# Will this change to a Trainium2 kernel pass its check?

The kernel runs 3 model parts in a row (sdxl, openelm, qwen317) on the 8 cores of one Trainium2 chip. It is written with Tile and Bass and kept as a source tree under src/, which a build step joins into one file. The check builds it, runs it in the instruction-level simulator with the race detector on, and compares the outputs with a reference. The source before the change passes.

## The change

~~~diff
--- a/src/sdxl/oproj.py
+++ b/src/sdxl/oproj.py
@@ -9,11 +9,11 @@
 def row_banks(k):
     return [k.bank("row", [P, 320])[:] for _ in range(2)]
 def own_rows_table(k):
-    table = np.zeros((64, 2, P), np.float32)
-    for j, b, i in np.ndindex(2, 2, 32):
-        table[32 * j + i, b, 64 * j + 32 * b + i] = 1
-    table = k.nc.inline_tensor(table.reshape(64, 2 * P), name="s_own_rows_table")
-    k.nc.gpsimd.dma_start(out=k.tile("s_own_rows")[0:64, :, :].rearrange("p b q -> p (b q)"), in_=table[:, :])
+    table = np.zeros((P, 2, 2, P), np.float32)
+    for j, c, b, i in np.ndindex(2, 2, 2, 32):
+        table[32 * (2 * j + c) + i, b, c, 64 * j + 32 * b + i] = 1
+    table = k.nc.inline_tensor(table.reshape(P, 4 * P), name="s_own_rows_table")
+    k.nc.gpsimd.dma_start(out=k.tile("s_own_rows")[:].rearrange("p b c q -> p (b c q)"), in_=table[:, :])
 def begin(k):
     outs, x = row_banks(k), k.tile("s_xown")
     own = lambda n, j: x[0:64, j * cfg.SPLIT : (j + 1) * cfg.SPLIT]
@@ -22,7 +22,7 @@
 def self_out(k, outs):
     nc, got, place, x1 = k.nc, k.tile("s_op_all"), k.tile("s_own_rows"), k.tile("s_x1")
     for c, out in enumerate(outs):
-        chain(nc, out, ((place[0:64, r % 2, :], got[0:64, r, c * 320 : (c + 1) * 320]) for r in range(8)), first=False)
+        chain(nc, out, ((place[:, r % 2, c, :], got[:, r, :]) for r in range(8)), first=False)
     h2, h2T = k.tile("s_h2"), k.tile("s_h2T")
     layer_norm_pair(k, halves(h2), outs, cfg.EPS, "s_ln2", lambda: warm(k, 3), lambda: warm(k, 6))
     for out, ps in zip(halves(x1), outs):
--- a/src/sdxl/plan.py
+++ b/src/sdxl/plan.py
@@ -46,9 +46,9 @@
     region("s_rec", [10], F32, "s_attn", "s_attn"),
     region("s_mix", [2, 320], BF16, "s_attn", "s_attn"),
     region("s_mixT", [2, 3, 128], BF16, "s_attn", "s_attn"),
-    region("s_op", [2, 2, 640], BF16, "s_attn", "s_oproj"),
-    region("s_op_all", [8, 640], BF16, "start", "s_oproj"),
-    region("s_own_rows", [2, 128], BF16, "start", "s_oproj"),
+    region("s_op", [4, 2, 320], BF16, "s_attn", "s_oproj"),
+    region("s_op_all", [8, 320], BF16, "start", "s_oproj"),
+    region("s_own_rows", [2, 2, 128], BF16, "start", "s_oproj"),
     region("s_memT", [16, 128], BF16, "s_attn", "s_ckv"),
     region("s_ckv", [2, 160], BF16, "s_ckv", "s_cq"),
     region("s_ckv_all", [8, 2, 160], BF16, "start", "s_cattn"),
--- a/src/sdxl/selfattn.py
+++ b/src/sdxl/selfattn.py
@@ -44,7 +44,7 @@
     for c in range(4):
         out = k.bank("mm", [P, 320])
         chain(k.nc, out[:], ((mT[:, kt, :], w[:, kt, c * 320 : (c + 1) * 320]) for kt in range(3)))
-        k.copy("av"[c % 2], op[:, c // 2, par, c % 2 * 320 : c % 2 * 320 + 320], out[:])
+        k.copy("av"[c % 2], op[:, c, par, :], out[:])
 def attend(k):
     ckv.prepare(k)
     vectors.turn(k)
@@ -54,7 +54,7 @@
     for n in range(len(PAIRS) + 2):
         if n < len(PAIRS):
             scores(k, n)
-            warm(k, (5, 3, 1, 0, 0)[n])
+            warm(k, (5, 3, 2, 1, 1)[n])
         if 0 <= n - 1 < len(PAIRS):
             turn(k, 2 * n - 2)
             turn(k, 2 * n - 1)
@@ -67,5 +67,5 @@
             partial(k, 0)
     partial(k, 1)
     src = k.tile("s_op")[:].rearrange("p j r c -> p (j r) c")
-    k.exchange.scatter("s_op_all", src, "R (S q) a c -> S (a q) R c", dst=k.tile("s_op_all")[0:64, :, :], hold="sent")
+    k.exchange.scatter("s_op_all", src, "R (S q) a c -> S (a q) R c", hold="sent")
 
~~~

## Review

The diff changes self-attention's partial output tile s_op, the gathered tile s_op_all and the table s_own_rows. This look starts from the hunks in src/sdxl/selfattn.py: how are s_op, par, the warm calls and the scatter with hold set up around the changed lines?

~~~text
$ cat -n src/sdxl/selfattn.py | sed -n '1,75p'
1	from src.common import vectors
2	from src.common.core import ACT, ALU, BF16, P, X
3	from src.common.linear import chain
4	from src.common.order import warm
5	from src.sdxl import ckv
6	from src.sdxl import config as cfg
7	from src.sdxl.qkv import keys, values
8	PAIRS = [((0, 0), (0, 1)), ((0, 2), (0, 3)), ((0, 4), (1, 4)), ((1, 0), (1, 1)), ((1, 2), (1, 3))]
9	LAST = {2: 0, 4: 1}
10	def scores(k, n):
11	    nc, banks = k.nc, [k.bank("mm", [P, 512]) for _ in range(2)]
12	    for half, kv in enumerate(("s_kv", "s_kv_peer")):
13	        for s, (par, h) in zip(banks, PAIRS[n]):
14	            m, rows = h // 2, slice(h % 2 * 64, h % 2 * 64 + 64)
15	            q = k.tile("s_QT")[rows, m, par:256:2]
16	            nc.tensor.matmul(s[:, half * 256 : half * 256 + 256], q, keys(k.tile(kv))[rows, m, :], start=True, stop=True)
17	    for i, s in enumerate(banks):
18	        u = 2 * n + i
19	        nmax = k.tile("s_nmax")[:, u : u + 1]
20	        nc.vector.tensor_reduce(out=nmax, in_=s[:], axis=X, op=ALU.max, negate=True)
21	        nc.scalar.activation(k.tile(f"s_P{u % 4}")[:], s[:], ACT.Exp, bias=nmax, scale=1.0)
22	def turn(k, u):
23	    p, pT, ps = k.tile(f"s_P{u % 4}"), k.tile(f"s_PT{u % 4}"), k.bank("tr", [P, 4, P], BF16)
24	    for kt in range(4):
25	        k.nc.tensor.transpose(ps[:, kt, :], p[:, kt * P : (kt + 1) * P], k.ident[:])
26	    k.copy("va"[u % 2], pT[:], ps[:])
27	def mix(k, u, outs):
28	    par, h = PAIRS[u // 2][u % 2]
29	    pT = k.tile(f"s_PT{u % 4}")
30	    for kt in range(4):
31	        V = values(k.tile("s_kv" if kt < 2 else "s_kv_peer"))
32	        k.nc.tensor.matmul(outs[par][:, h, :], pT[:, kt, :], V[:, kt % 2, h, :], start=kt == 0, stop=kt == 3)
33	def finish(k, par, outs):
34	    r = k.tile("s_rec")[:, par * 5 : par * 5 + 5]
35	    out = k.tile("s_mix")[:, par, :].rearrange("p (h e) -> p h e", e=64)
36	    k.nc.vector.reciprocal(r, outs[par][:, :, 64])
37	    k.nc.vector.tensor_mul(out, outs[par][:, :, 0:64], r.unsqueeze(2).to_broadcast([P, 5, 64]))
38	def partial(k, par):
39	    mix, mT, op, w = k.tile("s_mix"), k.tile("s_mixT")[:, par], k.tile("s_op"), k.tile("s_wo")
40	    ps = k.bank("tr", [P, 3, P], BF16)
41	    for kt, at in enumerate((0, 128, 192)):
42	        k.nc.tensor.transpose(ps[:, kt, :], mix[:, par, at : at + P], k.ident[:])
43	    k.nc.vector.tensor_copy(mT, ps[:])
44	    for c in range(4):
45	        out = k.bank("mm", [P, 320])
46	        chain(k.nc, out[:], ((mT[:, kt, :], w[:, kt, c * 320 : (c + 1) * 320]) for kt in range(3)))
47	        k.copy("av"[c % 2], op[:, c // 2, par, c % 2 * 320 : c % 2 * 320 + 320], out[:])
48	def attend(k):
49	    ckv.prepare(k)
50	    vectors.turn(k)
51	    for load in k.later:
52	        load()
53	    outs = [k.bank("acc", [P, 5, 65]) for _ in range(2)]
54	    for n in range(len(PAIRS) + 2):
55	        if n < len(PAIRS):
56	            scores(k, n)
57	            warm(k, (5, 3, 1, 0, 0)[n])
58	        if 0 <= n - 1 < len(PAIRS):
59	            turn(k, 2 * n - 2)
60	            turn(k, 2 * n - 1)
61	        if n >= 2:
62	            mix(k, 2 * n - 4, outs)
63	            mix(k, 2 * n - 3, outs)
64	            if n - 2 in LAST:
65	                finish(k, LAST[n - 2], outs)
66	        if n == len(PAIRS):
67	            partial(k, 0)
68	    partial(k, 1)
69	    src = k.tile("s_op")[:].rearrange("p j r c -> p (j r) c")
70	    k.exchange.scatter("s_op_all", src, "R (S q) a c -> S (a q) R c", dst=k.tile("s_op_all")[0:64, :, :], hold="sent")
~~~

Lines 54-57 and 69-70 show warm called in the first five of the loop's seven steps and s_op scattered with dst limited to 64 partitions and hold set to "sent". The import on line 4 points to src/common/order.py: what does warm issue, and on which memory?

~~~text
$ cat -n src/common/order.py | sed -n '1,60p'
1	from concourse import mybir
2	from src.common.core import P
3	class Filler:
4	    def __init__(self):
5	        self.queue = []
6	    def add(self, work):
7	        self.queue.append(work)
8	    def take(self, units):
9	        while units > 0 and self.queue:
10	            try:
11	                next(self.queue[0])
12	                units -= 1
13	            except StopIteration:
14	                self.queue.pop(0)
15	    def drain(self):
16	        self.take(10**6)
17	def warm(k, count, cols=512):
18	    ps = k.bank("warm", [P, 512])
19	    for _ in range(count):
20	        k.nc.tensor.matmul(ps[:, 0:cols], k.ident[:], k.zeros[:, 0:cols], start=True, stop=True)
21	def after(tc, later, earlier, reason):
22	    info = mybir.DependencyInfo(mybir.DependencyClass.Sync, mybir.DependencyReason.DATA)
23	    tc.add_manual_dep(later, earlier.name, info, reason=reason)
~~~

Lines 17-20 of order.py show warm taking a bank named "warm" even for count 0 and overwriting it with matmuls of ident and zeros. From the changed scatter call: where are scatter, its dst and hold parameters, and other calls of it?

~~~text
$ grep -rnE 'scatter\(|hold|dst=|Exchange\(|"s_op_all"|"s_op"|s_own_rows|own_rows_table|"warm"' src
src/sdxl/selfattn.py:39:    mix, mT, op, w = k.tile("s_mix"), k.tile("s_mixT")[:, par], k.tile("s_op"), k.tile("s_wo")
src/sdxl/selfattn.py:69:    src = k.tile("s_op")[:].rearrange("p j r c -> p (j r) c")
src/sdxl/selfattn.py:70:    k.exchange.scatter("s_op_all", src, "R (S q) a c -> S (a q) R c", dst=k.tile("s_op_all")[0:64, :, :], hold="sent")
src/sdxl/ckv.py:18:    k.exchange.gather("s_ckv_all", own[:].rearrange("p t c -> p (t c)"), "R p c -> S p R c", dst=k.tile("s_ckv_all")[:].rearrange("p r t c -> p r (t c)"), hold="sent")
src/sdxl/plan.py:49:    region("s_op", [2, 2, 640], BF16, "s_attn", "s_oproj"),
src/sdxl/plan.py:50:    region("s_op_all", [8, 640], BF16, "start", "s_oproj"),
src/sdxl/plan.py:51:    region("s_own_rows", [2, 128], BF16, "start", "s_oproj"),
src/sdxl/ffn.py:24:        k.exchange.gather(f"s_h3T_all{par}", own[:].rearrange("p k n -> p (k n)"), "R p c -> S p R c", hold="arrived" if par == 1 else None)
src/sdxl/ffn.py:44:    k.exchange.scatter(f"s_part_all{par}", part[:].rearrange("p j h c -> p (j h) c"), "R (S q) a c -> S (a q) R c", hold="arrived" if par == 1 else None)
src/sdxl/oproj.py:11:def own_rows_table(k):
src/sdxl/oproj.py:15:    table = k.nc.inline_tensor(table.reshape(64, 2 * P), name="s_own_rows_table")
src/sdxl/oproj.py:16:    k.nc.gpsimd.dma_start(out=k.tile("s_own_rows")[0:64, :, :].rearrange("p b q -> p (b q)"), in_=table[:, :])
src/sdxl/oproj.py:23:    nc, got, place, x1 = k.nc, k.tile("s_op_all"), k.tile("s_own_rows"), k.tile("s_x1")
src/qwen317/inputs.py:26:    k.exchange.gather("q_hT_all", hT[:].rearrange("p n q -> p (n q)"), "R p c -> S p R c", hold="arrived")
src/qwen317/ffn.py:18:    k.exchange.scatter("q_part_all", src, "R (S q) j c -> S (j q) R c")
src/schedule.py:41:    k.exchange.open(["s_kv_peer", "s_op_all", "s_ckv_all"], held=3)
src/schedule.py:43:    oproj.own_rows_table(k)
src/schedule.py:145:        k.exchange, k.filler, k.sems = Exchange(k), Filler(), Sems(k)
src/common/order.py:18:    ps = k.bank("warm", [P, 512])
src/common/exchange.py:21:    def _broadcast(self, name, src, dst, hold=None, **form):
src/common/exchange.py:22:        dst, local = self.k.tile(name)[:] if dst is None else dst, self.local.pop() if hold else None
src/common/exchange.py:24:        self._wait(name, inc, local, self.k.nc.gpsimd.remote_dma_broadcast_local_sem_inc, src, dst, hold)
src/common/exchange.py:25:    def _wait(self, name, inc, local, local_inc, src, dst, hold):
src/common/exchange.py:26:        if hold:
src/common/exchange.py:28:        self.cc.wait_inc(self.sems[name], inc, acquire=[dst], block_collective=hold == "arrived")
src/common/exchange.py:29:    def gather(self, name, src, pattern, dst=None, hold=None):
src/common/exchange.py:30:        return self._broadcast(name, src, dst, hold, repeat=pattern)
src/common/exchange.py:31:    def scatter(self, name, src, pattern, dst=None, hold=None):
src/common/exchange.py:32:        return self._broadcast(name, src, dst, hold, rearrange=pattern)
src/openelm/attn.py:52:    k.exchange.gather("o_h2T_all", hT[:].rearrange("p m c -> p (m c)"), "R p c -> S p R c", hold="arrived")
src/openelm/ffn.py:26:    k.exchange.scatter(f"o_part_all{half}", part[:], "R (S q) j c -> S (j q) R c", dst=k.tile(f"o_part_all{half}")[0:64, :, :], hold="arrived" if half == 0 else None)
src/openelm/qkv.py:33:    k.exchange.gather("o_kvT_all", kvT[:, 0:96], "R p c -> S p R c", hold="arrived")
~~~

Scatter lies in src/common/exchange.py, and its dst parameter becomes the acquired region in the wait of line 28; line 22 takes the full tile when dst is missing. This look reads that file: how does inc come about?

~~~text
$ cat -n src/common/exchange.py | sed -n '1,45p'
1	from concourse import mybir
2	from concourse.replica_groups import get_cc_xor_peer_info
3	from src.common.core import CORES
4	GROUPS = [list(range(CORES))]
5	class Exchange:
6	    def __init__(self, k):
7	        self.k, self.block, self.cc, self.sems = k, None, None, {}
8	    def zero(self, names):
9	        for n in names:
10	            self.k.nc.gpsimd.memset(self.k.tile(n)[:], 0.0)
11	    def open(self, names, held):
12	        self.close()
13	        tiles = [self.k.tile(n) for n in names]
14	        self.block = self.k.tc.collective(replica_groups=GROUPS, shared_outs=[t[:] for t in tiles], sems=len(names) + held)
15	        self.cc = self.block.__enter__()
16	        self.sems, self.local = dict(zip(names, self.cc.sems)), list(self.cc.sems[len(names) :])
17	    def close(self):
18	        if self.block is not None:
19	            self.block.__exit__(None, None, None)
20	            self.block = None
21	    def _broadcast(self, name, src, dst, hold=None, **form):
22	        dst, local = self.k.tile(name)[:] if dst is None else dst, self.local.pop() if hold else None
23	        inc = self.cc.remote_dma_broadcast_einops(dst, src, remote_sem=self.sems[name], local_sem=local, **form)
24	        self._wait(name, inc, local, self.k.nc.gpsimd.remote_dma_broadcast_local_sem_inc, src, dst, hold)
25	    def _wait(self, name, inc, local, local_inc, src, dst, hold):
26	        if hold:
27	            self.sent = self.cc.wait_inc(local, local_inc, acquire_for_writing=[src], block_collective=True)
28	        self.cc.wait_inc(self.sems[name], inc, acquire=[dst], block_collective=hold == "arrived")
29	    def gather(self, name, src, pattern, dst=None, hold=None):
30	        return self._broadcast(name, src, dst, hold, repeat=pattern)
31	    def scatter(self, name, src, pattern, dst=None, hold=None):
32	        return self._broadcast(name, src, dst, hold, rearrange=pattern)
33	    def swap(self, name, src):
34	        dst, sem, local = self.k.tile(name)[:], self.sems[name], self.local.pop()
35	        for arm in self.k.tc.SwitchCoreId([mybir.EngineType.Pool], n=128):
36	            peer = get_cc_xor_peer_info(arm.logical, 1)
37	            engines = bin(peer.peer_dma_mask).count("1")
38	            self.cc.remote_dma(dst, src, remote_sem=sem, local_sem=local, pid=peer.peer_pid, routing_id=peer.peer_routing_id, dma_engine_mask=peer.peer_dma_mask)
39	        self._wait(name, engines, local, engines, src, dst, "arrived")
40	    def to_first(self, name, src):
41	        dst, sem = self.k.tile(name), self.sems[name]
42	        for arm in self.k.tc.SwitchCoreId([mybir.EngineType.Pool], n=128):
43	            rank = arm.logical % CORES
44	            if rank:
45	                peer = get_cc_xor_peer_info(arm.logical, rank)
~~~

The grep that listed scatter calls also printed src/schedule.py lines 41, 43 and 145, with open, own_rows_table and the Exchange constructor. This look reads around them: where does own_rows_table stand against the exchange opening and k.later, and where are bank names set up?

~~~text
$ cat -n src/schedule.py | sed -n '18,80p'
18	from src.qwen317 import plan as q_plan
19	from src.sdxl import ckv, crossattn, ffn, ln1, load, oproj, qkv, selfattn
20	from src.sdxl import config as cfg
21	from src.sdxl.plan import REGIONS
22	LOADS = [
23	    "s_wk", "s_wv", "s_wq", "s_mem", "s_wckv", "s_wo",
24	    *[f"s_w{n}{j}" for n in ("cq", "co", "gate", "up", "down") for j in range(2)],
25	    "o_wq0", "o_wq1", "o_wkv", "o_wo0", "o_wo1", *[f"o_w{n}{c}" for n in ("gate", "up", "down") for c in range(2)],
26	    *[f"q_wgate{j}" for j in range(6)], *[f"q_wup{j}" for j in range(6)], "q_wdown0", "q_wdown1",
27	]
28	LAST = ["s_y_all0", "o_y_all0", "o_y_all1", "q_y_all"]
29	def at(k, stage):
30	    k.arena.now = AT[stage]
31	    k.stream.pump()
32	def resume(k, stage):
33	    k.stream.gate(k.exchange.sent)
34	    at(k, stage)
35	def sdxl(k):
36	    k.pid, k.pool_pid = k.nc.sync.partition_id(), k.nc.gpsimd.partition_id()
37	    load.x_tiles(k)
38	    load.columns(k)
39	    consts.early(k, cfg.EPS)
40	    qkv.prepare(k)
41	    k.exchange.open(["s_kv_peer", "s_op_all", "s_ckv_all"], held=3)
42	    o_load.halves(k)
43	    oproj.own_rows_table(k)
44	    small = vectors.load(k) + load.own_rows(k) + consts.late(k) + q_load.row_weights(k)
45	    k.later = o_load.rope_inputs(k) + o_load.mask_inputs(k) + o_load.gains(k)
46	    k.nc.gpsimd.tensor_copy(k.tile("s_cols32")[:], k.tile("s_cols")[:])
47	    k.stream.pump(until="s_wq")
48	    k.stream.small = small
49	    k.arena.set_banks(tr=(0, 1, 6, 7), warm=(5,))
50	    at(k, "s_ln1")
51	    k.stream.flush()
52	    warm(k, 16)
53	    ln1.run(k)
54	    at(k, "s_qkv")
55	    k.arena.set_banks(tr=(0, 1), mm=(2, 3, 4, 5), acc=(6, 7), stat=(7,), row=(2, 3, 4, 5), wide_row=(2, 4), warm=(6,))
56	    qkv.run(k)
57	    k.arena.now = AT["s_attn"]
58	    load.pad(k)
59	    resume(k, "s_attn")
60	    selfattn.attend(k)
61	    k.arena.now = AT["s_ckv"]
62	    ckv.project(k)
63	    x1 = oproj.begin(k)
64	    o_load.rope(k)
65	    o_load.mask(k)
66	    warm(k, 8)
67	    resume(k, "s_oproj")
68	    oproj.self_out(k, x1)
69	    k.exchange.open(["s_h3T_all1", "s_h3T_all0", "s_part_all1"], held=2)
70	    at(k, "s_cq")
71	    ffn.prepare(k)
72	    crossattn.queries(k)
73	    at(k, "s_cattn")
74	    crossattn.attend(k)
75	    at(k, "s_co")
76	    oproj.cross_out(k)
77	    at(k, "s_ln3")
78	    ffn.norm_and_gather(k)
79	    resume(k, "s_ffn1")
80	    k.arena.set_banks(tr=(0, 1), mm=(4, 5, 2, 3), wide=(6,), stat=(7,), warm=(7,))
~~~

Scatter's inc comes from remote_dma_broadcast_einops, whose use of the extra group is not shown. Schedule line 41 opens before line 43's table. Line 55 gives warm bank 6 and acc banks 6 and 7. The hazards are warm at n=3 and 4 overwriting acc, the s_op_all bytes, stale op reads and the send order. Where are bank and set_banks defined, and who takes acc?

~~~text
$ grep -rnE 'def bank|set_banks|bank\("acc"|def region|def copy|self\.banks|\.turns|"s_h2"|exchange\.zero|def zero|class Arena' src
src/sdxl/selfattn.py:53:    outs = [k.bank("acc", [P, 5, 65]) for _ in range(2)]
src/sdxl/crossattn.py:33:    nc, pcT, V, ps = k.nc, k.tile("s_PcT"), k.tile("s_Vc"), k.bank("acc", [P, 5, 65])
src/sdxl/plan.py:4:def region(name, shape, dtype, first, last, load=None):
src/sdxl/plan.py:60:    region("s_h2", [640], BF16, "s_oproj", "s_oproj"),
src/sdxl/oproj.py:26:    h2, h2T = k.tile("s_h2"), k.tile("s_h2T")
src/schedule.py:49:    k.arena.set_banks(tr=(0, 1, 6, 7), warm=(5,))
src/schedule.py:55:    k.arena.set_banks(tr=(0, 1), mm=(2, 3, 4, 5), acc=(6, 7), stat=(7,), row=(2, 3, 4, 5), wide_row=(2, 4), warm=(6,))
src/schedule.py:80:    k.arena.set_banks(tr=(0, 1), mm=(4, 5, 2, 3), wide=(6,), stat=(7,), warm=(7,))
src/schedule.py:85:    k.arena.set_banks(tr=(0, 1), mm=(2, 3, 6), bg=(4, 5), wide=(6, 3), acc=(7,), stat=(7,), warm=(7,))
src/schedule.py:102:    k.exchange.zero(["s_y_all1"])
src/schedule.py:111:    k.exchange.zero(LAST)
src/schedule.py:127:    k.arena.set_banks(tr=(0, 1), mm=(2, 3, 6, 7), bg=(4, 5), wide=(0, 1), warm=(4,))
src/common/arena.py:39:class Arena:
src/common/arena.py:42:        self.banks, self.turn = {}, {}
src/common/arena.py:49:    def set_banks(self, **groups):
src/common/arena.py:50:        self.banks, self.turn = groups, dict.fromkeys(groups, 0)
src/common/arena.py:51:    def bank(self, group, shape, dtype=mybir.dt.float32):
src/common/arena.py:52:        choice = self.banks[group]
src/common/core.py:17:    def bank(self, group, shape, dtype=F32):
src/common/core.py:19:    def copy(self, engine, out, in_):
src/common/consts.py:12:def copy(k, out, in_, engine=None):
src/common/exchange.py:8:    def zero(self, names):
src/openelm/attn.py:23:    outs = k.bank("acc", [P, 3, 65])
~~~

The matches put set_banks and bank in src/common/arena.py lines 49-52; the acc bank is taken in selfattn.py line 53 before crossattn line 33 in SDXL. Which of banks 6 and 7 does each outs entry get, and does each bank call create a separate tensor?

~~~text
$ cat -n src/common/arena.py | sed -n '1,75p'
1	from concourse import mybir
2	from src.common.stages import ORDER
3	SBUF_BYTES = 191 * 1024
4	BANKS = 8
5	BANK_BYTES = 2048
6	SIZES = {mybir.dt.float32: 4, mybir.dt.bfloat16: 2}
7	class Region:
8	    def __init__(self, name, shape, dtype, first, last, load=None):
9	        self.name, self.shape, self.dtype, self.first, self.last, self.offset = name, shape, dtype, first, last, None
10	        self.load = first if load is None else load
11	        size = SIZES[dtype]
12	        for n in shape[1:]:
13	            size *= n
14	        self.bytes = -(-size // 32) * 32
15	    def meets(self, other):
16	        return self.first <= other.last and other.first <= self.last
17	WEIGHTS = [(1, 1), (1, 0.5), (0.5, 0.5), (2, 1), (1, 2), (0, 1), (1, 0), (0.25, 0.5), (0.5, 1)]
18	def pack(regions, capacity=SBUF_BYTES):
19	    for n, (a, b) in enumerate(WEIGHTS):
20	        try:
21	            return place(sorted(regions, key=lambda r: -(r.bytes**a) * (r.last - r.first + 1) ** b), capacity)
22	        except MemoryError as e:
23	            if n == len(WEIGHTS) - 1:
24	                raise e
25	def place(regions, capacity):
26	    placed = []
27	    for r in regions:
28	        busy = sorted((o.offset, o.offset + o.bytes) for o in placed if o.meets(r))
29	        at = 0
30	        for lo, hi in busy:
31	            if at + r.bytes <= lo:
32	                break
33	            at = max(at, hi)
34	        if at + r.bytes > capacity:
35	            raise MemoryError(f"no room for {r.name} ({r.bytes} bytes, stages {r.first} to {r.last}) at {at}")
36	        r.offset = at
37	        placed.append(r)
38	    return {r.name: r for r in regions}
39	class Arena:
40	    def __init__(self, sbuf, psum, regions):
41	        self.sbuf, self.psum, self.regions, self.now, self.serial = sbuf, psum, pack(regions), 0, 0
42	        self.banks, self.turn = {}, {}
43	    def check(self, name):
44	        r = self.regions[name]
45	        assert r.first <= self.now <= r.last, f"{name} is planned for {ORDER[r.first]} to {ORDER[r.last]}, not {ORDER[self.now]}"
46	    def tile(self, name):
47	        r = self.regions[name]
48	        return self.sbuf.tile(list(r.shape), r.dtype, name=name, offset=r.offset)
49	    def set_banks(self, **groups):
50	        self.banks, self.turn = groups, dict.fromkeys(groups, 0)
51	    def bank(self, group, shape, dtype=mybir.dt.float32):
52	        choice = self.banks[group]
53	        first = choice[self.turn[group] % len(choice)]
54	        self.turn[group] += 1
55	        self.serial += 1
56	        return self.psum.tile(list(shape), dtype, name=f"{group}_{self.serial}", offset=first * BANK_BYTES)
~~~

Lines 49-56 restart turns and make a new psum tile at a fixed offset per call; with acc at (6, 7), outs[0] lands in bank 6, the bank of warm, while mix fills it from n=2. How does the Tile library treat two overlapping tiles at one offset: error, wait or silent reuse?

~~~text
$ grep -rnE '[Oo]verlap.*(tile|live|alloc|offset|slot)|released|(stale|another).*(tile|tensor|owner)|manual.*offset|offset: .*None|[Dd]eadlock' lib/concourse
(library or docs, not printed)
~~~

The search matched lines of tile_scheduler.py between 119 and 146; the treatment of tiles at one offset was not shown. What do the doc pages say of placed tiles, slots and a later tile at an occupied place?

~~~text
$ grep -rnE 'offset=|same (slot|offset|address|place|bytes)|overlap|slot.*(wait|release)|releas.*(tile|slot)|[Dd]eadlock' docs
(library or docs, not printed)
~~~

The matches name docs/trainium-docs/programming-models/02-tile.md lines 48-61, where tiles placed by hand may overlap and first writes gain waits. The full rule was cut there. Does the first write of a later tile wait for reads that come later in the program, and what follows if it does?

~~~text
$ cat -n docs/trainium-docs/programming-models/02-tile.md | sed -n '44,75p'
(library or docs, not printed)
~~~

Line 48 answers: the first write of a tile placed by hand is held back until every tile already written on those bytes is past its last use, so warm of n=3 must wait for finish(0) at n=4, which needs later PE matmuls of mix. Does Tile keep program order on one engine, or may it move the parked warm behind those?

~~~text
$ grep -rnE 'program order|reorder|out of order|in order|manual_schedule|priorit|parked|last use|tile_follow' docs/trainium-docs/programming-models/02-tile.md
(library or docs, not printed)
~~~

Line 110 says the default scheduler lets each idle engine take the ready instruction of best priority and keeps dependencies, not the written order; line 184 says a manual_schedule region keeps the written order on each engine that it lists, or on every engine if it has no list. Which one covers attend: does src/ use manual_schedule, and for which engines?

~~~text
$ grep -rnE 'manual_schedule|issue_after|tile_critical|TileContext\(|reuse_waits|psum_pool|tile_pool|sbuf_pool|sdxl\(k\)' src
src/schedule.py:35:def sdxl(k):
src/schedule.py:141:    with tc.sbuf_pool(name="arena", bufs=1) as sbuf, tc.psum_pool(name="banks", bufs=1) as psum, tc.manual_schedule():
src/schedule.py:146:        sdxl(k)
src/common/stream.py:17:        with k.tc.tile_critical(name=f"load_{name}", done={(sem, 16 * len(pieces)): [tile]}) as section:
src/common/pipeline.py:11:    with k.tc.tile_critical(name="mlp_hidden", done=done):
src/common/pipeline.py:36:    with k.tc.tile_critical(name="mlp_down", done=done):
~~~

The last result shows src/schedule.py line 141 opens manual_schedule with no engine list before sdxl(k) at line 146, so every engine keeps written order. That decides the warm hazard: PE cannot pass the parked warm of n=3. Packing of the resized regions and descriptor limits of the wider scatter stay open. Does the build stop on this cycle?

## Verdict

1. The change regroups the columns of s_op into 4 chunks of 320, widens the use of s_op_all and s_own_rows from partitions 0:64 to all 128, and raises warm from (5, 3, 1, 0, 0) to (5, 3, 2, 1, 1).
2. Layout: with the unchanged pattern and the new shape of s_op, chunk 2j+c, parity r and row q arrive at partition 32(2j+c)+16r+q. The table's row 32(2j+c)+i, with i = 16r+q, matches. Without dst, exchange.py line 22 takes the full tile, which line 28 acquires. Values should come out right on these lines.
3. Open: whether pack in arena.py places the resized regions without a new wait, and whether the broadcast accepts the new shape. Both weigh less.
4. Banks: schedule.py line 55 gives acc (6, 7) and warm (6,). arena.py lines 50-54 start at turn 0, and the grep for acc shows no earlier SDXL use, so outs[0] is in bank 6.
5. Before: mix first writes outs[0] at n=2 (selfattn.py line 62), after the loop's last warm matmul. Counts 0 at n=3 and 4 wrote nothing.
6. Now: warm at n=3 writes a new tile on bank 6. By 02-tile.md line 48 it waits for the last use of outs[0], which is finish(0) at n=4 (LAST, lines 64-65). That needs the matmuls of mix at n=3 and n=4, written after this warm on the same tensor engine.
7. The region of schedule.py line 141 holds all engines in written order. Warm waits for finish, finish for mix, mix for warm: a cycle, likely reported by the build.

Forecast: deadlock.

## The check

~~~text
tile_stack_sdxl_openelm_qwen317.py: 37 modules, 1468 lines
E   concourse.bass_interp.DeadlockException: Deadlock detected!
E   Tile warm_42_670 (needed by I-671, InstMatmult from src/common/order.py:20) is waiting for a slot of tag 'offset=12288 bytes=2048 bufs=1 align_bytes=32' of pool 'banks' (bufs=1); all of that tag's slots are held by acc_25_574.
E   Tile s_wco0_871 (needed by I-3715, InstRemoteWaitInc from src/common/stream.py:17) is waiting for a slot of tag 'offset=70400 bytes=12800 bufs=1 align_bytes=32' of pool 'arena' (bufs=1); live tiles on the bytes of that tag's free slots: s_PT1_618, s_PT2_638, s_PT3_645, s_kv_peer_134, s_wo_503.
E   If the tiles on a line above must be live at the same time, raise bufs= for their tag or give some of them another tag.
E   If tiles on the same bytes must be live at the same time, give one of them other bytes, for example with offset= or a larger ring window.
Core 0 deadlocked waiting for tile slot warm_42_670 (space=PSUM, bytes=262144, tag=Some("offset=12288 bytes=2048 bufs=1 align_bytes=32_banks_98")) in I-671
Core 0 deadlocked waiting for tile slot s_wco0_871 (space=SB, bytes=1638400, tag=Some("offset=70400 bytes=12800 bufs=1 align_bytes=32_arena_95")) in I-3715
(cores stuck: [0]; every core's waits and its program are in check.log)
1 failed
~~~

## Finding the cause

The build reports warm_42 parked on bank 6, held by acc_25: the predicted cycle. Taking the two acc banks in the other order could leave bank 6 to the par 1 accumulator, first written at n=4 after warm. Who else uses bank 7, through stat, and where does warm run in src/?

~~~text
$ grep -rnE '"stat"|warm\(k|"acc"|bank\([a-z]' src
src/sdxl/selfattn.py:53:    outs = [k.bank("acc", [P, 5, 65]) for _ in range(2)]
src/sdxl/selfattn.py:57:            warm(k, (5, 3, 2, 1, 1)[n])
src/sdxl/crossattn.py:33:    nc, pcT, V, ps = k.nc, k.tile("s_PcT"), k.tile("s_Vc"), k.bank("acc", [P, 5, 65])
src/sdxl/crossattn.py:45:    warm(k, 7)
src/sdxl/crossattn.py:50:    warm(k, 3)
src/sdxl/ffn.py:15:    layer_norm_pair(k, halves(h3), halves(x2), cfg.EPS, "s_ln3", lambda: warm(k, 3), lambda: warm(k, 6))
src/sdxl/ffn.py:46:    ps, x2, row = k.bank(group, [P, cfg.QUARTER]), k.tile("s_x2"), bias_row(k, "sdxl_b_down")
src/sdxl/oproj.py:27:    layer_norm_pair(k, halves(h2), outs, cfg.EPS, "s_ln2", lambda: warm(k, 3), lambda: warm(k, 6))
src/schedule.py:52:    warm(k, 16)
src/schedule.py:66:    warm(k, 8)
src/schedule.py:82:    warm(k, 12)
src/schedule.py:88:    warm(k, 8)
src/schedule.py:107:    warm(k, 14)
src/schedule.py:130:    warm(k, 18)
src/common/arena.py:51:    def bank(self, group, shape, dtype=mybir.dt.float32):
src/common/core.py:17:    def bank(self, group, shape, dtype=F32):
src/common/core.py:18:        return self.arena.bank(group, shape, dtype)
src/common/mlp.py:6:        gate, kw = k.bank(banks, [P, tokens]), {}
src/common/mlp.py:13:        up = k.bank(banks, [P, tokens])
src/common/mlp.py:22:        ps = k.bank(banks, [P, cols])
src/common/order.py:17:def warm(k, count, cols=512):
src/common/pipeline.py:8:    ps = [k.bank(banks, [P, tokens]) for _ in range(depth)]
src/common/pipeline.py:33:    ps = [k.bank(banks, [P, cols]) for _ in range(depth)]
src/common/norms.py:13:    ps = k.bank("stat", [128, 2])
src/common/norms.py:27:    ps, rstd = k.bank("stat", [128, 1]), s[:, 4:5]
src/openelm/attn.py:23:    outs = k.bank("acc", [P, 3, 65])
src/openelm/ffn.py:28:    ps, got = k.bank(group, [P, cfg.PIECE]), k.tile(f"o_part_all{half}")
src/openelm/load.py:32:    ps = k.bank("stat", [P, 64])
~~~

The bank list for self-attention on schedule line 55 gives stat bank 7, which acc also lists. The build's message is brief; this look in check.log is to show which instructions besides the first warm matmul of n=3 are held back.

~~~text
$ grep -rnE 'waiting for|Deadlock|Error|order.py|held by|I-67[0-9]' check.log
2:Core 0, ins I-673, InstMatmult from src/sdxl/selfattn.py:25 deadlocked waiting for instruction I-671, InstMatmult from src/common/order.py:20 to start in instruction I-673
3:Core 0, ins I-674, InstMatmult from src/sdxl/selfattn.py:25 deadlocked waiting for instruction I-673, InstMatmult from src/sdxl/selfattn.py:25 to start in instruction I-674
4:Core 0, ins I-675, InstMatmult from src/sdxl/selfattn.py:25 deadlocked waiting for instruction I-673, InstMatmult from src/sdxl/selfattn.py:25 to start in instruction I-675
5:Core 0, ins I-675, InstMatmult from src/sdxl/selfattn.py:25 deadlocked waiting for instruction I-674, InstMatmult from src/sdxl/selfattn.py:25 to start in instruction I-675
6:Core 0, ins I-676, InstMatmult from src/sdxl/selfattn.py:25 deadlocked waiting for instruction I-674, InstMatmult from src/sdxl/selfattn.py:25 to start in instruction I-676
7:Core 0, ins I-676, InstMatmult from src/sdxl/selfattn.py:25 deadlocked waiting for instruction I-673, InstMatmult from src/sdxl/selfattn.py:25 to start in instruction I-676
8:Core 0, ins I-676, InstMatmult from src/sdxl/selfattn.py:25 deadlocked waiting for instruction I-675, InstMatmult from src/sdxl/selfattn.py:25 to start in instruction I-676
9:Core 0, ins I-677, InstTensorCopy from src/common/core.py:20 deadlocked waiting for instruction I-676, InstMatmult from src/sdxl/selfattn.py:25 to complete in instruction I-677
10:Core 0, ins I-677, InstTensorCopy from src/common/core.py:20 deadlocked waiting for instruction I-673, InstMatmult from src/sdxl/selfattn.py:25 to complete in instruction I-677
11:Core 0, ins I-677, InstTensorCopy from src/common/core.py:20 deadlocked waiting for instruction I-674, InstMatmult from src/sdxl/selfattn.py:25 to complete in instruction I-677
12:Core 0, ins I-677, InstTensorCopy from src/common/core.py:20 deadlocked waiting for instruction I-675, InstMatmult from src/sdxl/selfattn.py:25 to complete in instruction I-677
13:Core 0, ins I-679, InstMatmult from src/sdxl/selfattn.py:25 deadlocked waiting for instruction I-676, InstMatmult from src/sdxl/selfattn.py:25 to start in instruction I-679
14:Core 0, ins I-680, InstMatmult from src/sdxl/selfattn.py:25 deadlocked waiting for instruction I-679, InstMatmult from src/sdxl/selfattn.py:25 to start in instruction I-680
15:Core 0, ins I-681, InstMatmult from src/sdxl/selfattn.py:25 deadlocked waiting for instruction I-679, InstMatmult from src/sdxl/selfattn.py:25 to start in instruction I-681
16:Core 0, ins I-681, InstMatmult from src/sdxl/selfattn.py:25 deadlocked waiting for instruction I-680, InstMatmult from src/sdxl/selfattn.py:25 to start in instruction I-681
17:Core 0, ins I-682, InstMatmult from src/sdxl/selfattn.py:25 deadlocked waiting for instruction I-680, InstMatmult from src/sdxl/selfattn.py:25 to start in instruction I-682
18:Core 0, ins I-682, InstMatmult from src/sdxl/selfattn.py:25 deadlocked waiting for instruction I-679, InstMatmult from src/sdxl/selfattn.py:25 to start in instruction I-682
[cut]
~~~

The lists show stat in src/common/norms.py and src/openelm/load.py and no norm call inside the loop of attend as printed; check.log shows matmuls of turn (selfattn.py line 25) queued behind I-671 from order.py line 20. Does taking the two acc banks in reverse, with the added warm counts kept, remove the cycle?

The message names tile warm_42 for I-671 (src/common/order.py line 20), waiting for bank 6 (offset 12288 = 6 * 2048), held by acc_25. acc_25 is outs[0] of src/sdxl/selfattn.py line 53, since schedule.py line 55 sets acc (6, 7) and warm (6,). Mix first writes it at n=2; its last use is finish(0) at n=4. The warm counts raised from 0 to 1 on line 57 for n=3 and n=4 put a write of bank 6 in between. That write waits for finish(0), while manual_schedule at schedule.py line 141 holds later mix matmuls behind it. With the banks reversed, bank 6 holds outs[1], first written by the pair (1, 4) in the mix at n=4, after the last warm of the loop.

~~~diff
--- a/src/sdxl/selfattn.py
+++ b/src/sdxl/selfattn.py
@@ -50,7 +50,7 @@
     vectors.turn(k)
     for load in k.later:
         load()
-    outs = [k.bank("acc", [P, 5, 65]) for _ in range(2)]
+    outs = [k.bank("acc", [P, 5, 65]) for _ in range(2)][::-1]
     for n in range(len(PAIRS) + 2):
         if n < len(PAIRS):
             scores(k, n)
~~~

The build likely orders everything, because bank 6 is unwritten by the accumulators until the last warm of attend has been issued, and the turn count of acc stays the same for later users. The kernel likely passes with the warm counts and the 128-partition layout intact.

~~~text
tile_stack_sdxl_openelm_qwen317.py: 37 modules, 1468 lines
Relative error of output 0 in the simulator: 5.029e-03
Relative error of output 1 in the simulator: 6.229e-03
Relative error of output 2 in the simulator: 7.345e-03
1 passed
~~~

## Why

In src/sdxl/selfattn.py the new counts add a warm matmul at n=2, 3 and 4. Those of n=3 and n=4 write bank 6 (schedule.py line 55), where outs[0] (acc_25) lay, first written by mix at n=2 and last read by finish(0) at n=4, after mix matmuls written behind the n=3 warm. By 02-tile.md, every engine keeps its written order inside a manual_schedule region without engines= (schedule.py line 141). The build stopped with warm_42 waiting for the slot held by acc_25; check.log shows transposes of turn held behind I-671. Reversing only the two acc banks passed; the n=3 and n=4 matmuls were not tried apart.

In these runs, the build failed when a warm matmul of attend lay between the first write and last read of its accumulator on bank 6, and the kernel passed when none did.

Read before the verdict: src/sdxl/selfattn.py:1-75, src/common/order.py:1-60, src/common/exchange.py:1-45, src/schedule.py:18-80, src/common/arena.py:1-75, docs/trainium-docs/programming-models/02-tile.md:44-75.
